# Will this change to a Trainium2 kernel pass its check?

The kernel runs 3 model parts in a row (pythia410, gru, glmedge) on the 8 cores of one Trainium2 chip. It is written with Tile and Bass and kept as a source tree under src/, which a build step joins into one file. The check builds it, runs it in the instruction-level simulator with the race detector on, and compares the outputs with a reference. The source before the change passes.

## The change

~~~diff
--- a/src/gru/mlp.py
+++ b/src/gru/mlp.py
@@ -8,7 +8,7 @@
     pe.wait(m.h_in[s1], *m.wo_in)
     done = pe.mark(chain(pe, bank.f32(s1 - s0, B), [(m.wo[:, i, :], m.hT[:, s0 + 1:s1 + 1, i, :]) for i in range(KT)]))
     x, x1 = odd.rearrange("p c t -> p (c t)")[:, cols], m.x1[:, 0:n]
-    dve.wait(done, v.ready)
+    dve.wait(done, v.ready, m.x1_free)
     a = dve.mark(dve.eng.scalar_tensor_tensor(m.x1h[:, cols], bank.f32(n), v.f32("g_b_o"), x, op0=ALU.add, op1=ALU.add))
     b = dve.mark(dve.eng.scalar_tensor_tensor(x1, bank.f32(n), v.f32("g_b_o"), x, op0=ALU.add, op1=ALU.add))
     bank.free = (b,)
@@ -46,6 +46,7 @@
     root.free = (r,)
     dve.wait(r, done)
     a = dve.mark(dve.eng.tensor_tensor(out, out, m.x1[:, 0:n].unsqueeze(1).to_broadcast([P, 2, n]), op=ALU.mult))
+    m.x1_free = a
     act.wait(a, m.hid_sent)
     for u in range(2):
         ins = act.eng.activation(m.hid[:, u * n:u * n + n], out[:, u, :], ACT.Relu, bias=m.bup[:, u:u + 1])
--- a/src/gru/plan.py
+++ b/src/gru/plan.py
@@ -13,6 +13,6 @@
     t, end = arena.table("g", table(), at)
     m = SimpleNamespace(**t)
     m.bank_free, m.sent, m.state_in, m.th_free, m.h_in = [None] * 2, [None] * 2, None, None, {}
-    m.hid_sent, m.rows_sent, m.x1_in, m.turn = None, (), {}, 0
+    m.hid_sent, m.x1_free, m.rows_sent, m.x1_in, m.turn = None, None, (), {}, 0
     return m, end
 
--- a/src/schedule.py
+++ b/src/schedule.py
@@ -96,16 +96,18 @@
             yield from steps.step(w.L, w.g, w.X, s)
 def gru_rows(w):
     L, g, k, ring = w.L, w.g, w.k, w.ring
+    def enter(s0, s1):
+        yield from g_mlp.project(L, g, w.v, ring, w.X, w.p.odd, s0, s1)
+        yield from g_mlp.center(L, g, k, ring, s0, s1)
+    yield from enter(*GROUPS[0])
     for n, (s0, s1) in enumerate(GROUPS):
-        if n < 3:
-            yield from g_mlp.project(L, g, w.v, ring, w.X, w.p.odd, s0, s1)
-        yield from g_mlp.center(L, g, k, ring, s0, s1)
         yield from g_mlp.widen(L, g, k, ring, w.X, s0, s1)
-        if n == 2:
-            yield from g_mlp.project(L, g, w.v, ring, w.X, w.p.odd, *GROUPS[3])
+        if n in (1, 2):
+            yield from enter(*GROUPS[n + 1])
         yield from g_mlp.narrow(L, g, k, ring, w.X, w.Q, w.y1d[n], s0, s1)
         if n == 0:
             yield from g_mlp.first(L, g, k, ring, w.X, w.e.yg[:])
+            yield from enter(*GROUPS[1])
 def glm_keys(w):
     for q in range(6):
         yield from e_prepare.keys(w.L, w.e, w.k, w.ring, q)
@@ -149,17 +151,17 @@
     ("NPNPN FF N TTTP FF UUUU POL FFFF X L",
      "FLO BB F BBBB UU FF BBBBB UUX L BBBBBBBBB",
      "FFFF O F BB F BBBB UU FF C BBBBB UUC KKLL BBBBBBBBB",
-     "X FFFFFFFF GGGGG FC BB F M L BBBBBBBB FF GGRT UU BBBB O BCUU GGG BBBB R GG BBBBB X L",
-     "RR FFFFFFFF R GG BB BBBB C K BBBB K BBBB LL RRR BC BBBB GGGGG BBBBB R",
-     "FF RR UU KK RFF GG C UU"),
-    ("AC E FFF E FFF E EE RR GGGGG EEEEE B BBBBBB FFFFFF R BB E GG EE RR E E B BBBBBB L R E BB B EE R BBBB BBBBB R",),
-    ("R EEE R R W R CC W",),
+     "X FFFFFFFF GGGGG FC BB F M L BBBBBBBB FF GGRT UU BBBB CO B GGG BBBB R GG BBBBB UUX L",
+     "RR FFFFFFFF R GG BB K BBBB C BBBB K BBBB C B R BBBBBBBBB",
+     "GGGGG LL RR FF KK C FF U R GG UUU"),
+    ("AC E R FFF R E GGGGG RR FFF E EE B EEEEE BBBBBB FFFFFF R GG E BB R EE B RR E L E BBBBBB RR",),
+    ("E BB B BBBB EE BBBBB R R R R EEE R CC W",),
     ("R",),
 )
 def parts(w):
     chains = dict(P=prepares(w), N=norms(w.L, w.p, w.k, w.ring), F=fronts(w), U=ups(w), X=spreads(w), B=backs(w), C=close(w), T=late_sends(w), O=others(w), G=gru_steps(w), R=gru_rows(w), W=fillers(w), A=tables(w),
                   M=g_prepare.mlp(w.L, w.g, w.v, w.ring), K=glm_keys(w), E=glm(w), L=later_loads(w))
-    rows = [*w.y0d[0:3], w.y1d[0]], [w.y0d[3], *w.y1d[1:3]], [w.y0d[4], w.y2d], [w.y1d[3]]
+    rows = [*w.y0d[0:3], w.y1d[0]], [w.y0d[3], w.y1d[1]], [w.y0d[4], w.y1d[2], w.y2d], [w.y1d[3]]
     begin(w)
     for lines, done in zip(ORDER, rows, strict=True):
         play(chains, *lines)
~~~

## Review

The change moves project and center of group 2 and center of group 3 ahead of the preceding narrow and adds m.x1_free. What do the functions in src/gru/mlp.py read, write and wait for?

~~~text
$ cat -n src/gru/mlp.py | sed -n '1,80p'
1	from src.common.names import ACT, ALU, P
2	from src.common.norms import inverse_root
3	from src.common.pe import chain, turn
4	from src.gru.config import B, EPS, KT
5	def project(L, m, v, ring, X, odd, s0, s1):
6	    pe, dve, n, cols = L.pe, L.dve, (s1 - s0) * B, slice(s0 * B, s1 * B)
7	    bank = ring.take(pe)
8	    pe.wait(m.h_in[s1], *m.wo_in)
9	    done = pe.mark(chain(pe, bank.f32(s1 - s0, B), [(m.wo[:, i, :], m.hT[:, s0 + 1:s1 + 1, i, :]) for i in range(KT)]))
10	    x, x1 = odd.rearrange("p c t -> p (c t)")[:, cols], m.x1[:, 0:n]
11	    dve.wait(done, v.ready)
12	    a = dve.mark(dve.eng.scalar_tensor_tensor(m.x1h[:, cols], bank.f32(n), v.f32("g_b_o"), x, op0=ALU.add, op1=ALU.add))
13	    b = dve.mark(dve.eng.scalar_tensor_tensor(x1, bank.f32(n), v.f32("g_b_o"), x, op0=ALU.add, op1=ALU.add))
14	    bank.free = (b,)
15	    dve.wait(b)
16	    m.x1_in[s0] = dve.mark(dve.eng.tensor_tensor(m.x1l[:, cols], x1, m.x1h[:, cols], op=ALU.subtract))
17	    m.xa_in, _ = X.x1.gather(m.xa[:, :, 0:n], m.x1h[:, cols], "R p t -> S p R t", a)
18	    yield 8 * (0.004 + n * 0.00047)
19	def center(L, m, k, ring, s0, s1):
20	    pe, act, dve, n = L.pe, L.act, L.dve, (s1 - s0) * B
21	    bank = ring.take(pe)
22	    pe.wait(m.xa_in, k.rest)
23	    a = pe.mark(chain(pe, bank.f32(n), [(k.avg[:], m.xa[:, i, 0:n]) for i in range(KT)]))
24	    dve.wait(a)
25	    m.c_in = []
26	    for half in (slice(0, KT // 2), slice(KT // 2, KT)):
27	        c = m.cc[:, half, 0:n]
28	        m.c_in.append(dve.mark(dve.eng.tensor_tensor(c, m.xa[:, half, 0:n], bank.f32(n).unsqueeze(1).to_broadcast([P, KT // 2, n]), op=ALU.subtract)))
29	        act.wait(m.c_in[-1])
30	        m.sq_in = act.mark(act.eng.square(m.sq[:, half, 0:n], c))
31	    bank.free = (m.c_in[-1],)
32	    yield 8 * (0.004 + n * 0.00047)
33	def widen(L, m, k, ring, X, s0, s1):
34	    pe, act, dve, n = L.pe, L.act, L.dve, (s1 - s0) * B
35	    bank = ring.take(pe)
36	    pe.wait(*m.c_in, *m.wup_ready)
37	    out = bank.f32(2, n)
38	    for u in range(2):
39	        ins = chain(pe, out[:, u, :], [(m.wup[:, i, u * P:(u + 1) * P], m.cc[:, i, 0:n]) for i in range(KT)])
40	    done = pe.mark(ins)
41	    yield 16 * (0.004 + n * 0.00047)
42	    pe.wait(m.sq_in)
43	    root, r = yield from inverse_root(L, k, ring, [m.sq[:, i, :] for i in range(KT)], n, EPS, m.rs)
44	    act.wait(r, m.x1_in[s0])
45	    r = act.mark(act.eng.copy(m.x1[:, 0:n], root.f32(n)))
46	    root.free = (r,)
47	    dve.wait(r, done)
48	    a = dve.mark(dve.eng.tensor_tensor(out, out, m.x1[:, 0:n].unsqueeze(1).to_broadcast([P, 2, n]), op=ALU.mult))
49	    act.wait(a, m.hid_sent)
50	    for u in range(2):
51	        ins = act.eng.activation(m.hid[:, u * n:u * n + n], out[:, u, :], ACT.Relu, bias=m.bup[:, u:u + 1])
52	    a = act.mark(ins)
53	    bank.free = (a,)
54	    m.turn = 1 - m.turn
55	    m.hg_in, m.hid_sent = X.hid.gather(m.hg[:, m.turn, :, 0:2 * n], m.hid[:, 0:2 * n], "R p x -> S p R x", a)
56	    yield n * 0.0022
57	def narrow(L, m, k, ring, X, Q, y1d, s0, s1):
58	    pe, act, n = L.pe, L.act, (s1 - s0) * B
59	    blocks = [(at, min(P, n - at)) for at in range(0, n, P)]
60	    bank, hg = ring.take(pe), m.hg[:, m.turn]
61	    out = [bank.f32(2, P)[0:rows, j, :] for j, (_, rows) in enumerate(blocks)]
62	    pe.wait(m.x1_in[s0], m.brow_in, k.ready, *m.wdn_in)
63	    for j, (at, rows) in enumerate(blocks):
64	        t = slice(s0 * B + at, s0 * B + at + rows)
65	        chain(pe, out[j], [(k.ones[0:1, 0:rows], m.brow[:]), (m.x1h[:, t], k.ident[:]), (m.x1l[:, t], k.ident[:])], first=(j == 0), last=False)
66	    pe.wait(m.hg_in)
67	    for j, (at, rows) in reversed(list(enumerate(blocks))):
68	        a = pe.mark(chain(pe, out[j], [(hg[:, i // 2, i % 2 * n + at:i % 2 * n + at + rows], m.wdn[:, i, :]) for i in range(2 * KT)], first=False, last=(j == 0)))
69	    act.wait(a, *m.rows_sent)
70	    for j, (_, rows) in enumerate(blocks):
71	        m.y1_in = act.mark(act.eng.copy(m.rows[0:rows, j, :], out[j]))
72	    bank.free = (m.y1_in,)
73	    m.rows_sent = []
74	    for j, (at, rows) in enumerate(blocks):
75	        dst, src = y1d[at:at + rows, :].rearrange("p (r c) -> p r c", c=P), m.rows[0:rows, j, :]
76	        m.rows_sent += [Q.store(dst[:, 0, :], src, m.y1_in), X.first.send(("y1", "y1b")[j], lambda rank, dst=dst: dst[:, rank, :], src, m.y1_in)]
77	    yield len(blocks) * 16 * 0.066
78	def first(L, m, k, ring, X, yg):
79	    pe, dve = L.pe, L.dve
80	    bank = ring.take(pe)
~~~

The lines show xa filled by X.x1.gather in project and read in center, and cc, sq and x1 shared by all groups. Hazards: xa overwritten by a peer, x1 overwritten, rows not stored. What do the chains of src/schedule.py hold?

~~~text
$ cat -n src/schedule.py | sed -n '1,78p'
1	from src.common import consts
2	from src.common.weave import play
3	from src.glmedge import attend as e_attend
4	from src.glmedge import loads as e_loads
5	from src.glmedge import prepare as e_prepare
6	from src.glmedge import project as e_project
7	from src.glmedge.output import output
8	from src.gru import loads as g_loads
9	from src.gru import mlp as g_mlp
10	from src.gru import prepare as g_prepare
11	from src.gru import steps
12	from src.gru.config import GROUPS
13	from src.pythia410 import attend, loads, prepare
14	from src.pythia410.down import down
15	from src.pythia410.ln import first, norm, norms, send, spread, warm
16	from src.pythia410.qkv import qkv
17	from src.pythia410.total import total
18	from src.pythia410.up import table, up
19	def first_loads(w):
20	    p, S, Q = w.p, w.S, w.Q
21	    loads.vectors(p, S, w.pi, 0)
22	    loads.biases(p, S, w.pi)
23	    loads.angles(p, S, w.pi)
24	    loads.first_tokens(p, Q, w.pi)
25	    loads.qkv_weights(p, Q, w.pi)
26	def begin(w):
27	    L, S, Q, k, p, ring = w.L, w.S, w.Q, w.k, w.p, w.ring
28	    loads.own_tokens(p, S, w.pi, w.pid)
29	    loads.up_weights(p, S, w.pi)
30	    loads.vectors(p, S, w.pi, 1)
31	    table(L, p, k)
32	    p.warmed = warm(L, ring, 7, p.xin[:, 1, 0:128], p.xin[:, 1, 0:512], *p.x_in[1])
33	    norm(L, p, k, 0)
34	    consts.rest(L, k)
35	    first(L, p, k, ring, 0)
36	def prepares(w):
37	    L, k, p, ring = w.L, w.k, w.p, w.ring
38	    prepare.qkv(L, p, k, ring)
39	    yield 0.0
40	    prepare.angles(L, p, k, ring)
41	    yield 0.0
42	    prepare.up(L, p, ring)
43	    yield 0.0
44	    prepare.constants(L, p, k)
45	    yield 0.0
46	def others(w):
47	    L, k, v, g, e = w.L, w.k, w.v, w.g, w.e
48	    g_loads.vectors(v, w.S, w.gi, w.pid)
49	    e_loads.vectors(v, w.S, w.ei)
50	    yield 0.0
51	    e_prepare.tables(L, e)
52	    e_loads.angles(e, w.S, w.ei)
53	    yield 0.0
54	    v.turn(L, w.ring.take(L.pe), k.ident, k.ready)
55	    yield from g_prepare.state(L, g, v, k, w.ring)
56	    yield from e_prepare.rotation(L, e, k)
57	def fronts(w):
58	    L, p, k, ring = w.L, w.p, w.k, w.ring
59	    for c in range(5):
60	        yield from qkv(L, p, k, ring, c)
61	        for t in (2 * c, 2 * c + 1):
62	            yield from attend.peaks(L, p, k, ring, t)
63	def spreads(w):
64	    for c in range(1, 5):
65	        yield from spread(w.L, w.p, c)
66	def ups(w):
67	    for c in range(5):
68	        yield from up(w.L, w.p, w.k, w.ring, c)
69	def tables(w):
70	    table(w.L, w.p, w.k)
71	    yield 0.0
72	def fillers(w):
73	    while True:
74	        warm(w.L, w.ring, 2, w.k.ident[:], w.k.wide[:], w.k.rest)
75	        yield 0.5
76	def backs(w):
77	    L, p, k, ring = w.L, w.p, w.k, w.ring
78	    stages = (attend.shift, attend.weights, attend.mix)
~~~

The project and center functions share xa, cc, sq and x1 among groups. The remaining lines of src/schedule.py hold gru_rows and ORDER. Which letter stands at which place before the change?

~~~text
$ cat -n src/schedule.py | sed -n '79,158p'
79	    for c in range(5):
80	        ts = (2 * c, 2 * c + 1)
81	        for f, t in [(f, t) for f in stages for t in ts] if c < 4 else [(f, t) for t in ts for f in stages]:
82	            yield from f(L, p, k, ring, t)
83	        yield from attend.turn_mix(L, p, k, ring, c)
84	        yield from down(L, p, ring, w.X, c)
85	def late_sends(w):
86	    for c in range(1, 5):
87	        send(w.p, w.X, c, w.p.recv_in[0] if c == 4 else None)
88	        yield 0.0
89	def close(w):
90	    for c in range(5):
91	        yield from total(w.L, w.p, w.k, w.ring, w.X, w.Q, c, w.y0d)
92	def gru_steps(w):
93	    for c in range(4):
94	        yield from steps.drive(w.L, w.g, w.k, w.p.xg, w.p.xg_in, c)
95	        for s in (2 * c, 2 * c + 1):
96	            yield from steps.step(w.L, w.g, w.X, s)
97	def gru_rows(w):
98	    L, g, k, ring = w.L, w.g, w.k, w.ring
99	    for n, (s0, s1) in enumerate(GROUPS):
100	        if n < 3:
101	            yield from g_mlp.project(L, g, w.v, ring, w.X, w.p.odd, s0, s1)
102	        yield from g_mlp.center(L, g, k, ring, s0, s1)
103	        yield from g_mlp.widen(L, g, k, ring, w.X, s0, s1)
104	        if n == 2:
105	            yield from g_mlp.project(L, g, w.v, ring, w.X, w.p.odd, *GROUPS[3])
106	        yield from g_mlp.narrow(L, g, k, ring, w.X, w.Q, w.y1d[n], s0, s1)
107	        if n == 0:
108	            yield from g_mlp.first(L, g, k, ring, w.X, w.e.yg[:])
109	def glm_keys(w):
110	    for q in range(6):
111	        yield from e_prepare.keys(w.L, w.e, w.k, w.ring, q)
112	def glm(w):
113	    L, e, k, ring = w.L, w.e, w.k, w.ring
114	    yield from e_project.rms(L, e, w.v, k, ring, w.pid, w.g.yg_in)
115	    yield from e_project.project(L, e, ring)
116	    yield from e_project.rotate(L, e, k, ring)
117	    yield from e_attend.scores(L, e, k, ring)
118	    yield from e_attend.soft(L, e, k, ring)
119	    yield from e_attend.mix(L, e, ring, w.X)
120	    yield from output(L, e, k, ring, w.X, w.Q, w.pid, w.y2d)
121	def later_loads(w):
122	    S, p, g, e = w.S, w.p, w.g, w.e
123	    S.longest, S.ahead = 512, 8
124	    S.lane.wait(p.land_in[1])
125	    loads.down_weights(p, S, w.pi)
126	    yield 0.0
127	    g_loads.recurrent(g, S, w.gi, w.pid)
128	    yield 0.0
129	    loads.columns(p, S, w.pi, w.pid)
130	    for q in range(2):
131	        e_loads.keys(e, S, w.ei, q)
132	    yield 0.0
133	    g_loads.mlp(g, S, w.gi)
134	    yield 0.0
135	    S.ahead = 3
136	    for q in range(2, 6):
137	        e_loads.keys(e, S, w.ei, q)
138	        yield 0.0
139	        if q == 3:
140	            S.lane.wait(p.xg_in[1])
141	            e_loads.kv_weights(e, S, w.ei)
142	            e_loads.values(e, S, w.ei)
143	            yield 0.0
144	            e_loads.q_weights(e, S, w.ei, *p.xT_in[4], p.xT_done[3])
145	            yield 0.0
146	    e_loads.out_weights(e, S, w.ei, p.xT_done[4])
147	    yield 0.0
148	ORDER = (
149	    ("NPNPN FF N TTTP FF UUUU POL FFFF X L",
150	     "FLO BB F BBBB UU FF BBBBB UUX L BBBBBBBBB",
151	     "FFFF O F BB F BBBB UU FF C BBBBB UUC KKLL BBBBBBBBB",
152	     "X FFFFFFFF GGGGG FC BB F M L BBBBBBBB FF GGRT UU BBBB O BCUU GGG BBBB R GG BBBBB X L",
153	     "RR FFFFFFFF R GG BB BBBB C K BBBB K BBBB LL RRR BC BBBB GGGGG BBBBB R",
154	     "FF RR UU KK RFF GG C UU"),
155	    ("AC E FFF E FFF E EE RR GGGGG EEEEE B BBBBBB FFFFFF R BB E GG EE RR E E B BBBBBB L R E BB B EE R BBBB BBBBB R",),
156	    ("R EEE R R W R CC W",),
157	    ("R",),
158	)
~~~

Line 2 of src/schedule.py imports play from src/common/weave. What does play do with each letter, with a space, and with a chain whose generator has ended or still has steps left?

~~~text
$ cat -n src/common/weave.py | sed -n '1,40p'
1	def run(*stages):
2	    for s in stages:
3	        for _ in s:
4	            pass
5	def play(chains, *lines):
6	    for letter in "".join(lines).replace(" ", ""):
7	        if next(chains[letter], None) is None:
8	            raise ValueError(f"no piece of {letter} is left")
~~~

Project sends through X.x1.gather and widen through X.hid.gather. Where is gather defined, and where do xa and these exchanges appear?

~~~text
$ grep -rnE 'gather|\.x1\b|X\.first|\.hid\b|xa_in|xa\b' src
src/main.py:75:            w.X.first.settle()
src/gru/mlp.py:10:    x, x1 = odd.rearrange("p c t -> p (c t)")[:, cols], m.x1[:, 0:n]
src/gru/mlp.py:17:    m.xa_in, _ = X.x1.gather(m.xa[:, :, 0:n], m.x1h[:, cols], "R p t -> S p R t", a)
src/gru/mlp.py:22:    pe.wait(m.xa_in, k.rest)
src/gru/mlp.py:23:    a = pe.mark(chain(pe, bank.f32(n), [(k.avg[:], m.xa[:, i, 0:n]) for i in range(KT)]))
src/gru/mlp.py:28:        m.c_in.append(dve.mark(dve.eng.tensor_tensor(c, m.xa[:, half, 0:n], bank.f32(n).unsqueeze(1).to_broadcast([P, KT // 2, n]), op=ALU.subtract)))
src/gru/mlp.py:45:    r = act.mark(act.eng.copy(m.x1[:, 0:n], root.f32(n)))
src/gru/mlp.py:48:    a = dve.mark(dve.eng.tensor_tensor(out, out, m.x1[:, 0:n].unsqueeze(1).to_broadcast([P, 2, n]), op=ALU.mult))
src/gru/mlp.py:51:        ins = act.eng.activation(m.hid[:, u * n:u * n + n], out[:, u, :], ACT.Relu, bias=m.bup[:, u:u + 1])
src/gru/mlp.py:55:    m.hg_in, m.hid_sent = X.hid.gather(m.hg[:, m.turn, :, 0:2 * n], m.hid[:, 0:2 * n], "R p x -> S p R x", a)
src/gru/mlp.py:76:        m.rows_sent += [Q.store(dst[:, 0, :], src, m.y1_in), X.first.send(("y1", "y1b")[j], lambda rank, dst=dst: dst[:, rank, :], src, m.y1_in)]
src/gru/mlp.py:86:    m.yg_in, _ = X.yg.gather(yg, m.yT[:], "R p t -> S p R t", a)
src/gru/plan.py:9:            ("x1h", (P, STEPS * B), BF16), ("x1l", (P, STEPS * B), BF16), ("xa", (P, KT, MOST), BF16), ("cc", (P, KT, MOST), BF16),
src/gru/steps.py:39:    m.h_in[s + 1], m.sent[s % 2] = X.state.gather(m.hT[:, s + 1], m.mine[:, s % 2, :], "R p t -> S p R t", out)
src/common/exchange.py:6:    def gather(self, dst, src, pattern, *after):
src/pythia410/down.py:12:            ins = chain(pe, s[:, a, :], [(m.wo[:, cols], m.mixT[:, r, :])] + [(m.wdn[:, i, cols], m.hid[:, r, i, :]) for i in range(4)])
src/pythia410/total.py:17:        m.xg_in[c], m.odd_sent = X.odd.gather(m.xg[:, :, c * P:(c + 1) * P], m.odd[:, c, :], "R p t -> S p R t", o)
src/pythia410/total.py:33:    m.rows_sent = Q.store(dst[:, :, 0, :], m.rowsT[:], r), X.first.send("y0", lambda rank: dst[:, :, rank, :], m.rowsT[:], r)
src/pythia410/ln.py:51:    m.land_in[c], _ = X.xhat.gather(m.land[:, c % 3], m.xs[:, c - 1], "R p k t -> S p R k t", m.xs_in[c], *after)
src/pythia410/up.py:14:        m.hid_in[c] = act.mark(act.eng.activation(m.hid[:, c % 2, h, :], bank.f32(CH), ACT.Gelu_apprx_tanh, bias=m.bup[:, h:h + 1]))
src/glmedge/output.py:27:    m.y2_sent = Q.store(dst[:, 0, :], m.y2b[:], a), X.first.send("y2", lambda rank: dst[:, rank, :], m.y2b[:], a)
src/glmedge/attend.py:72:    m.mixg_in, m.mixb_sent = X.mix.gather(m.mixg[:], m.mixb[:].rearrange("p g b -> p (g b)"), "R p x -> S p R x", a)
~~~

Line 6 of src/common/exchange.py defines gather; play raises when a chain is spent and leaves unplayed pieces out. What does gather wait for, which semaphore counts arrivals, and does any turn or token protect xa in the receiver?

~~~text
$ cat -n src/common/exchange.py | sed -n '1,60p'
1	class Channel:
2	    def __init__(self, tc, lanes, name, depth=2):
3	        self.pool, self.depth, self.k = lanes.pool, depth, 0
4	        self.arrive = [tc.alloc_semaphore(f"{name}_arrive{i}") for i in range(depth)]
5	        self.sent = [tc.alloc_semaphore(f"{name}_sent{i}") for i in range(depth)]
6	    def gather(self, dst, src, pattern, *after):
7	        return self._send(dst, src, dict(repeat=pattern), after)
8	    def swap(self, dst, src, pattern, *after):
9	        return self._send(dst, src, dict(rearrange=pattern), after)
10	    def _send(self, dst, src, how, after):
11	        g, (turn, i) = self.pool.eng, divmod(self.k, self.depth)
12	        self.k += 1
13	        self.pool.wait(*after)
14	        ins = g.remote_dma_broadcast_einops(dst, src, remote_sem=self.arrive[i], local_sem=self.sent[i], **how)
15	        return (self.arrive[i], 16 * (turn + 1)), (self.sent[i], g.remote_dma_broadcast_local_sem_inc * (turn + 1))
16	    def settle(self, lane):
17	        inc = self.pool.eng.remote_dma_broadcast_local_sem_inc
18	        for i in range(min(self.k, self.depth)):
19	            turns = (self.k - i - 1) // self.depth + 1
20	            lane.wait((self.sent[i], inc * turns), (self.arrive[i], 16 * turns))
21	def hello(tc, lanes):
22	    heard, told = tc.alloc_semaphore("hello"), tc.alloc_semaphore("hello_told")
23	    ins = lanes.pool.eng.remote_sem_update_broadcast(heard, told)
24	    return (heard, ins.ins.remote_sem_inc()), (told, ins.ins.local_sem_inc())
~~~

No token guards xa in a receiver, so a peer must be held back by its own waits. What are GROUPS, STEPS, B and MOST, and who uses them?

~~~text
$ grep -rnE 'GROUPS|STEPS|MOST|^B\b|KT\b.*=|EPS.*=' src/gru
src/gru/config.py:2:STEPS, B, KT = 8, 64, 8
src/gru/config.py:3:GROUPS = ((0, 1), (1, 3), (3, 6), (6, 8))
src/gru/config.py:4:MOST = 192
src/gru/config.py:5:EPS = 1e-5
src/gru/mlp.py:28:        m.c_in.append(dve.mark(dve.eng.tensor_tensor(c, m.xa[:, half, 0:n], bank.f32(n).unsqueeze(1).to_broadcast([P, KT // 2, n]), op=ALU.subtract)))
src/gru/mlp.py:68:        a = pe.mark(chain(pe, out[j], [(hg[:, i // 2, i % 2 * n + at:i % 2 * n + at + rows], m.wdn[:, i, :]) for i in range(2 * KT)], first=False, last=(j == 0)))
src/gru/plan.py:3:from src.gru.config import B, KT, MOST, STEPS
src/gru/plan.py:7:            ("wdn", (P, 2 * KT, P), BF16), ("bcol", (P, 3, B), BF16), ("h0", (B, 9, P), BF16), ("hT", (P, STEPS + 1, KT, B), BF16),
src/gru/plan.py:9:            ("x1h", (P, STEPS * B), BF16), ("x1l", (P, STEPS * B), BF16), ("xa", (P, KT, MOST), BF16), ("cc", (P, KT, MOST), BF16),
src/gru/plan.py:10:            ("sq", (P, KT, MOST), BF16), ("x1", (P, MOST), F32), ("rs", (P, 2), F32), ("hid", (P, 2 * MOST), BF16), ("hg", (P, 2, CORES, 2 * MOST), BF16),
~~~

Channel.gather returns (arrive, 16 per turn); narrow waits for hg_in on PE. A peer's step can hold project back through h_in. Which engines run drive and step, how many pieces does each yield, and what does the state gather wait for?

~~~text
$ cat -n src/gru/steps.py | sed -n '1,60p'
1	from src.common.names import ACT, ALU
2	from src.gru.config import B, KT
3	def drive(L, m, k, xg, xg_in, c):
4	    pe, bank = L.pe, m.banks[c % 2]
5	    pe.wait(xg_in[c], m.bank_free[c % 2], m.bcol_in, *m.win_in, k.ready)
6	    n = 2 * B
7	    bias = m.bcol[:].unsqueeze(2).to_broadcast([128, 3, 2, B])
8	    pe.eng.matmul(bank.f32(3, 2, B), k.ident[:], bias, start=True, stop=False)
9	    for g in range(3):
10	        for i in range(KT):
11	            pe.eng.matmul(bank.f32(4, n)[:, g, :], m.win[:, i, g, :], xg[:, i, c * n:(c + 1) * n], start=False, stop=(g == 2 and i == KT - 1))
12	        yield 0.6
13	def step(L, m, X, s):
14	    pe, act, dve = L.pe, L.act, L.dve
15	    c, e, q = s // 2, dve.eng, m.banks[s // 2 % 2].f32(4, 2, B)[:, :, s % 2, :]
16	    pe.wait(m.h_in[s], *m.wbk_in)
17	    for g in range(3):
18	        for i in range(KT):
19	            ins = pe.eng.matmul(q[:, (0, 1, 3)[g], :], m.wbk[:, i, g, :], m.hT[:, s, i, :], start=False, stop=False, skip_group_check=True)
20	    done = pe.mark(ins)
21	    yield 0.8
22	    act.wait(done, m.th_free)
23	    t = act.mark(act.eng.activation(m.th[:].rearrange("p (a b) -> p a b", a=2), q[:, 0:2, :], ACT.Tanh, scale=0.5))
24	    dve.wait(t)
25	    a = dve.mark(e.scalar_tensor_tensor(m.rb[:], m.th[:, 0:B], 1.0, q[:, 3, :], op0=ALU.add, op1=ALU.mult))
26	    dve.wait(a)
27	    m.bank_free[c % 2] = a = dve.mark(e.scalar_tensor_tensor(m.rb[:], m.rb[:], 0.5, q[:, 2, :], op0=ALU.mult, op1=ALU.add))
28	    act.wait(a)
29	    n = act.mark(act.eng.activation(m.nt[:], m.rb[:], ACT.Tanh))
30	    z = dve.mark(e.tensor_scalar(m.z[:], m.th[:, B:2 * B], 0.5, 0.5, op0=ALU.mult, op1=ALU.add))
31	    dve.wait(z)
32	    m.th_free = dve.mark(e.tensor_scalar(m.u[:], m.z[:], -1.0, 1.0, op0=ALU.mult, op1=ALU.add))
33	    v = dve.mark(e.tensor_tensor(m.v[:], m.z[:], m.state[:], op=ALU.mult))
34	    dve.wait(n, m.th_free)
35	    w = dve.mark(e.tensor_tensor(m.w[:], m.nt[:], m.u[:], op=ALU.mult))
36	    dve.wait(w, v, m.sent[s % 2])
37	    out = dve.mark(e.tensor_tensor(m.mine[:, s % 2, :], m.w[:], m.v[:], op=ALU.add))
38	    dve.mark(e.tensor_tensor(m.state[:], m.w[:], m.v[:], op=ALU.add))
39	    m.h_in[s + 1], m.sent[s % 2] = X.state.gather(m.hT[:, s + 1], m.mine[:, s % 2, :], "R p t -> S p R t", out)
40	    yield 0.0
~~~

Narrow is lines 57 to 77 of src/gru/mlp.py; first starts at line 78 and was cut after line 80. What does first wait for, and how many pieces does it yield?

~~~text
$ cat -n src/gru/mlp.py | sed -n '78,95p'
78	def first(L, m, k, ring, X, yg):
79	    pe, dve = L.pe, L.dve
80	    bank = ring.take(pe)
81	    pe.wait(m.y1_in)
82	    a = pe.mark(turn(pe, bank.bf16(m.rows.dtype, B), m.rows[0:B, 0, :], k.ident))
83	    dve.wait(a)
84	    a = dve.mark(dve.eng.tensor_copy(m.yT[:], bank.bf16(m.rows.dtype, 48)))
85	    bank.free = (a,)
86	    m.yg_in, _ = X.yg.gather(yg, m.yT[:], "R p t -> S p R t", a)
87	    m.rows_sent.append(a)
88	    yield 0.07
~~~

The config lines gave groups of 1, 2, 3 and 2 steps with B 64; the lines of src/gru/steps.py gave drive three pieces and each step two. The widen function yields from inverse_root, whose piece count decides which letter R is which stage; src/gru/mlp.py line 2 imports it from src/common/norms. How many pieces does inverse_root yield, and which bank does it return?

~~~text
$ cat -n src/common/norms.py | sed -n '1,50p'
1	from src.common.names import ALU, P
2	from src.common.pe import chain
3	def power(L, k, col, v, eps):
4	    dve, pool, n = L.dve, L.pool, v.shape[0]
5	    a = dve.mark(dve.eng.tensor_scalar(col, v, eps, None, op0=ALU.add))
6	    pool.wait(k.ready, a)
7	    return pool.mark(pool.eng.tensor_tensor(col, col, k.power[0:n, :], op=ALU.pow))
8	def inverse_root(L, k, ring, tiles, n, eps, col):
9	    pe, blocks = L.pe, [(at, min(P, n - at)) for at in range(0, n, P)]
10	    bank = ring.take(pe)
11	    v = [bank.f32(2)[0:rows, j:j + 1] for j, (_, rows) in enumerate(blocks)]
12	    for (at, rows), out in zip(blocks, v):
13	        ins = chain(pe, out, [(t[:, at:at + rows], k.avg[:, 0:1]) for t in tiles])
14	    L.dve.wait(pe.mark(ins))
15	    done = [power(L, k, col[0:rows, j:j + 1], v[j], eps) for j, (_, rows) in enumerate(blocks)]
16	    yield 0.3
17	    pe.wait(*done, k.wide_in)
18	    for j, (at, rows) in enumerate(blocks):
19	        ins = pe.eng.matmul(bank.f32(n)[:, at:at + rows], col[0:rows, j:j + 1].to_broadcast([rows, P]), k.ident32[0:rows, 0:rows], start=True, stop=True)
20	    return bank, pe.mark(ins)
~~~

The lines showed that inverse_root adds one yield, so widen gives three pieces. Gates for xa of groups 2 and 3 are h_in[6] and h_in[8]. The C letters move too: what does total send, wait for and yield?

~~~text
$ cat -n src/pythia410/total.py | sed -n '1,60p'
1	from src.common.names import ACT, ALU, BF16, CORES, P
2	from src.common.pe import turn
3	from src.pythia410.config import CH
4	def total(L, m, k, ring, X, Q, c, y0d):
5	    pe, act, dve = L.pe, L.act, L.dve
6	    bank = ring.take(pe)
7	    s = bank.f32(CH)
8	    pe.wait(m.xc_in, m.recv_in[c])
9	    for j in range(2):
10	        pe.eng.matmul(s[:, j * P:(j + 1) * P], m.xc[:, 2 * c + j, :], k.ident[:], start=(j == 0), stop=False)
11	    for i in range(CORES):
12	        ins = pe.eng.matmul(s, k.ident[:], m.recv[:, i, :], start=False, stop=(i == CORES - 1))
13	    a = pe.mark(ins)
14	    if c < 4:
15	        dve.wait(a)
16	        o = dve.mark(dve.eng.tensor_scalar(m.odd[:, c, :], s[:, 1:CH:2], m.bout[:], None, op0=ALU.add))
17	        m.xg_in[c], m.odd_sent = X.odd.gather(m.xg[:, :, c * P:(c + 1) * P], m.odd[:, c, :], "R p t -> S p R t", o)
18	        act.wait(o)
19	    act.wait(a, m.y_read)
20	    y = act.mark(act.eng.activation(m.y0T[:], s, ACT.Identity, bias=m.bout[:]))
21	    bank.free = (y,)
22	    yield 1.1
23	    bank = ring.take(pe)
24	    pe.wait(y)
25	    out = bank.bf16(BF16, 2, P)
26	    for j in range(2):
27	        ins = turn(pe, out[:, j, :], m.y0T[:, j * P:(j + 1) * P], k.ident)
28	    m.y_read = b = pe.mark(ins)
29	    act.wait(b, *m.rows_sent)
30	    r = act.mark(act.eng.copy(m.rowsT[:], out))
31	    bank.free = (r,)
32	    dst = y0d[c].rearrange("(j p) (r c) -> p j r c", p=P, c=P)
33	    m.rows_sent = Q.store(dst[:, :, 0, :], m.rowsT[:], r), X.first.send("y0", lambda rank: dst[:, :, rank, :], m.rowsT[:], r)
34	    yield 0.13
~~~

Backs ends each c with down, which swaps partial sums; the second C letter in line 4 of part 0 now stands before the B that it followed. What does down send on X.part, what does it wait for, and how many pieces does it yield?

~~~text
$ cat -n src/pythia410/down.py | sed -n '1,50p'
1	from src.common.names import CORES, P
2	from src.common.pe import chain
3	from src.pythia410.config import CH
4	def down(L, m, ring, X, c):
5	    pe, act, r = L.pe, L.act, c % 2
6	    for dd in range(CORES // 2):
7	        bank = ring.take(pe)
8	        s = bank.f32(2, CH)
9	        pe.wait(m.mixT_in[c], m.hid_in[c], *m.wdn_in)
10	        for a in range(2):
11	            cols = slice((2 * dd + a) * P, (2 * dd + a + 1) * P)
12	            ins = chain(pe, s[:, a, :], [(m.wo[:, cols], m.mixT[:, r, :])] + [(m.wdn[:, i, cols], m.hid[:, r, i, :]) for i in range(4)])
13	            if a == 0:
14	                yield 0.62
15	        b = pe.mark(ins)
16	        act.wait(b, m.part_sent, m.cs_in)
17	        m.part_in[c] = act.mark(act.eng.copy(m.part[:, 2 * dd:2 * dd + 2, :], s))
18	        bank.free = (m.part_in[c],)
19	        yield 0.62
20	    m.mixT_free[r] = m.hid_free[r] = b
21	    m.recv_in[c], m.part_sent = X.part.swap(m.recv[:], m.part[:], "R p S t -> S p R t", m.part_in[c], m.xg_in.get(c - 1))
22	    yield 0.0
~~~

The lines showed swap gated by xg_in of the c before, and down yielding nine pieces. Does the changed kernel pass its check?

## Verdict

1. Project 2, center 2 and center 3 move before the preceding narrow, x1 gets a wait, letters and row lists move. R keeps 25 pieces; narrow 1 is R15 in part 1, narrow 2 is R21 in part 2, as rows lists.
2. Heaviest risk: gather has no token, so a peer's group 2 may overwrite xa while center 1 reads. Before, narrow 1's hg_in stood ahead. Now project 2 (R13) waits for h_in[6], sent by G21, placed after center 1 (R9) in part 0; step's DVE output follows those DVE reads. Project 3 (R19) waits for h_in[8], sent by G28, after center 2 (R14). Closed.
3. cc, sq and x1: each enter follows the whole preceding widen, whose dve.wait(r, done) covers ACT and PE; x1_free is an earlier DVE mark. hg: narrow 1 (R15) precedes project 3, hence any peer's widen 3, and m.turn, set at R12, next changes at R18. Closed.
4. recv: swap 4, now in part 2, finds xg_in[3] from C7 in part 0; C9 and C10 follow. Closed.

Forecast: passes.

## The check

~~~text
tile_stack_pythia410_gru_glmedge.py: 40 modules, 1375 lines
Relative error of output 0 in the simulator: 3.566e-03
Relative error of output 1 in the simulator: 4.819e-03
Relative error of output 2 in the simulator: 5.914e-03
1 passed
~~~

## What the pass rests on

The check passed with three relative errors below 6e-3, so the verdict held. The wait on h_in[6] orders a peer's group 2 write into xa after center 1 because of the letters R GG in part 0. Which lines of docs name the race detector?

~~~text
$ grep -rnE '[Rr]ace detect|RaceCondition|happens.before|vector clock' docs
(library or docs, not printed)
~~~

Three lines of part 0 hold R GG; the one meant is in its last line. Which lines of src wait on state arrivals, hg_in, xg_in or yg_in?

~~~text
$ grep -rnE 'h_in\[|hg_in|xg_in|yg_in|mixg_in|recv_in|land_in|R GG' src
src/gru/mlp.py:8:    pe.wait(m.h_in[s1], *m.wo_in)
src/gru/mlp.py:56:    m.hg_in, m.hid_sent = X.hid.gather(m.hg[:, m.turn, :, 0:2 * n], m.hid[:, 0:2 * n], "R p x -> S p R x", a)
src/gru/mlp.py:67:    pe.wait(m.hg_in)
src/gru/mlp.py:87:    m.yg_in, _ = X.yg.gather(yg, m.yT[:], "R p t -> S p R t", a)
src/gru/steps.py:3:def drive(L, m, k, xg, xg_in, c):
src/gru/steps.py:5:    pe.wait(xg_in[c], m.bank_free[c % 2], m.bcol_in, *m.win_in, k.ready)
src/gru/steps.py:16:    pe.wait(m.h_in[s], *m.wbk_in)
src/gru/steps.py:39:    m.h_in[s + 1], m.sent[s % 2] = X.state.gather(m.hT[:, s + 1], m.mine[:, s % 2, :], "R p t -> S p R t", out)
src/gru/prepare.py:19:    m.h_in[0] = dve.mark(dve.eng.tensor_copy(m.hT[:, 0], out[:, 0:8, :]))
src/gru/prepare.py:20:    bank.free = (m.h_in[0],)
src/schedule.py:87:        send(w.p, w.X, c, w.p.recv_in[0] if c == 4 else None)
src/schedule.py:94:        yield from steps.drive(w.L, w.g, w.k, w.p.xg, w.p.xg_in, c)
src/schedule.py:116:    yield from e_project.rms(L, e, w.v, k, ring, w.pid, w.g.yg_in)
src/schedule.py:126:    S.lane.wait(p.land_in[1])
src/schedule.py:142:            S.lane.wait(p.xg_in[1])
src/schedule.py:154:     "X FFFFFFFF GGGGG FC BB F M L BBBBBBBB FF GGRT UU BBBB CO B GGG BBBB R GG BBBBB UUX L",
src/schedule.py:155:     "RR FFFFFFFF R GG BB K BBBB C BBBB K BBBB C B R BBBBBBBBB",
src/schedule.py:156:     "GGGGG LL RR FF KK C FF U R GG UUU"),
src/schedule.py:157:    ("AC E R FFF R E GGGGG RR FFF E EE B EEEEE BBBBBB FFFFFF R GG E BB R EE B RR E L E BBBBBB RR",),
src/pythia410/down.py:21:    m.recv_in[c], m.part_sent = X.part.swap(m.recv[:], m.part[:], "R p S t -> S p R t", m.part_in[c], m.xg_in.get(c - 1))
src/pythia410/total.py:8:    pe.wait(m.xc_in, m.recv_in[c])
src/pythia410/total.py:17:        m.xg_in[c], m.odd_sent = X.odd.gather(m.xg[:, :, c * P:(c + 1) * P], m.odd[:, c, :], "R p t -> S p R t", o)
src/pythia410/plan.py:23:    m.xh_in, m.xh_done, m.x_in, m.xs_in, m.land_in, m.xT_in, m.xT_done, m.vec_in = {}, {}, {}, {}, {}, {0: [None] * 2}, {}, {}
src/pythia410/plan.py:26:    m.part_in, m.part_sent, m.mix_in, m.recv_in, m.y_read, m.rows_sent, m.xg_in = {}, None, {}, {}, None, (), {}
src/pythia410/ln.py:15:    m.xh_in[j] = dve.mark(e.tensor_scalar(x, x, m.mv[:, j, 0:1], m.rs[:, j:j + 1], op0=ALU.subtract, op1=ALU.mult))
src/pythia410/ln.py:18:    pe.wait(m.xh_in[j], k.ready)
src/pythia410/ln.py:51:    m.land_in[c], _ = X.xhat.gather(m.land[:, c % 3], m.xs[:, c - 1], "R p k t -> S p R k t", m.xs_in[c], *after)
src/pythia410/ln.py:54:    dve.wait(m.land_in[c], m.xT_done.get(c - 2))
src/glmedge/output.py:8:    pe.wait(m.mixg_in, *m.wo_in)
src/glmedge/project.py:5:def rms(L, m, v, k, ring, pid, yg_in):
src/glmedge/project.py:7:    act.wait(yg_in)
src/glmedge/attend.py:72:    m.mixg_in, m.mixb_sent = X.mix.gather(m.mixg[:], m.mixb[:].rearrange("p g b -> p (g b)"), "R p x -> S p R x", a)
~~~

The src lines show R GG in line 156 of src/schedule.py, with h_in waited for in project and step. What does the check report when G20 and G21 come before center 1?

The order R GG at the end of part 0 puts step 5, whose state gather raises h_in[6], behind center 1 on every core. Project 2 of a peer waits for h_in[6] on PE before it gathers group 2 into the one xa buffer, so that wait proves that center 1 has read xa. With GG R the state leaves before center 1 reads, and h_in[7] is first waited for by step 7, after center 2. Nothing then orders a peer's write into xa behind the reads of center 1, which should give a data race.

~~~diff
--- a/src/schedule.py
+++ b/src/schedule.py
@@ -153,7 +153,7 @@
      "FFFF O F BB F BBBB UU FF C BBBBB UUC KKLL BBBBBBBBB",
      "X FFFFFFFF GGGGG FC BB F M L BBBBBBBB FF GGRT UU BBBB CO B GGG BBBB R GG BBBBB UUX L",
      "RR FFFFFFFF R GG BB K BBBB C BBBB K BBBB C B R BBBBBBBBB",
-     "GGGGG LL RR FF KK C FF U R GG UUU"),
+     "GGGGG LL RR FF KK C FF U GG R UUU"),
     ("AC E R FFF R E GGGGG RR FFF E EE B EEEEE BBBBBB FFFFFF R GG E BB R EE B RR E L E BBBBBB RR",),
     ("E BB B BBBB EE BBBBB R R R R EEE R CC W",),
     ("R",),
~~~

The build should succeed, and the run should stop with a RaceCondition on g_xa between a peer's gather of group 2 and a read of g_xa by center 1, on PE or DVE; likely no deadlock and no SemaphoreRace.

~~~text
tile_stack_pythia410_gru_glmedge.py: 40 modules, 1375 lines
E   concourse.bass_interp.WorkerRaceCondition: Worker process crashed during simulation: 2 (exit code 1), 3 (exit code 1), 4 (exit code 1), 5 (exit code 1), 6 (exit code 1), 7 (exit code 1), 8 (exit code 1)
E   Worker 2 raised bass_rust.RaceCondition: Multi-core race on timed_kernel/g_xa_164: prior op issued by core 1, current op issued by core 6 (detected on core 1)
E   WRITE(timed_kernel/g_xa_164) without proper synchronization with prior op READ(timed_kernel/g_xa_164) which is core 1 PE instruction #1119, but this WRITE is only synchronized with core 1 PE instructions through #1112.
E   Prior Instruction I-6610 :  PE Matmult out=[dt.float32@bank5_set:[[512, 128], [1, 128]]] in=[dt.bfloat16@timed_kernel/g_xa_164_set+1152:[[1536, 128], [1, 128]], dt.bfloat16@timed_kernel/k_avg_96_set:[[128, 128], [1, 128]]] start_tensor_calc=False stop_tensor_calc=False tile_size=(128, 128) tile_position=(0, 0)  layer=timed_kernel
E   Current Instruction I-8458 :  PL RemoteDMABroadcastHostgenTriggerAnt wait:S[lane_dve]>=191 out=[dt.bfloat16@timed_kernel/g_xa_164_set:[[1536, 128], [1, 1536]]] in=[dt.bfloat16@timed_kernel/g_x1h_162_set+192:[[512, 128], [1, 192]]] contiguous_bytes=384 remote_sem=162 remote_sem_name=x1_arrive0 local_sem_update=SyncUpdate(sync_type='semaphore', id=164, ant_name='x1_sent0', update_mode='sem-add-imm', update_value=16, update_reg=None) src_stride_d=0 src_stride_i=262144 src_stride_j=0 dst_stride_s=384 dst_stride_i=262144 dst_stride_j=0 dim_i=128 dim_j=1 dst_shared=False cce=0 cce_dtype=0 replica_group_size=8 port_peer_only=False  layer=timed_kernel
E   Prior READ AP: PhysicalAccessPattern(ap=[[1536, 128], [1, 128]], offset=1152, dtype=dt.bfloat16, dynamic_ap_info=None, memref='timed_kernel/g_xa_164', memsetref='timed_kernel/g_xa_164_set', shape_register=None, bass_ap=None)
E   Current WRITE AP: PhysicalAccessPattern(ap=[[1536, 128], [1, 192]], offset=1152, dtype=dt.bfloat16, dynamic_ap_info=None, memref='timed_kernel/g_xa_164', memsetref='timed_kernel/g_xa_164_set', shape_register=None, bass_ap=None)
E   Shadow view of prior READ:1256
E   Shadow view of current WRITE:1477
E   Prior Instruction Traceback:
E     File "test_sim_stack_pythia410_gru_glmedge.py", line 1161, in test_tile_stack_pythia410_gru_glmedge
E       _rtest()
E     File "test_sim_stack_pythia410_gru_glmedge.py", line 867, in test_tile_stack_pythia410_gru_glmedge
E       _ret = tile_stack_pythia410_gru_glmedge_kernel(tc, ins, outs)
E     File "src/main.py:44, in tile_stack_pythia410_gru_glmedge_kernel
E       store(tc, w, schedule__parts(w), tensors)
E     File "src/main.py:65, in store
E       rows = next(parts)
E     File "src/schedule.py:167, in schedule__parts
E       common_weave__play(chains, *lines)
E     File "src/common/weave.py:7, in common_weave__play
E       if next(chains[letter], None) is None:
E     File "src/schedule.py:110, in schedule__gru_rows
E       yield from enter(*gru_config__GROUPS[1])
E     File "src/schedule.py:101, in enter
E       yield from gru_mlp__center(L, g, k, ring, s0, s1)
E     File "src/gru/mlp.py:23, in gru_mlp__center
E       a = pe.mark(common_pe__chain(pe, bank.f32(n), [(k.avg[:], m.xa[:, i, 0:n]) for i in range(gru_config__KT)]))
E     File "src/common/pe.py:3, in common_pe__chain
E       ins = pe.eng.matmul(out, w, x, start=(first and i == 0), stop=(last and i == len(pairs) - 1))
E   Current Instruction Traceback:
E     File "test_sim_stack_pythia410_gru_glmedge.py", line 1161, in test_tile_stack_pythia410_gru_glmedge
E       _rtest()
E     File "test_sim_stack_pythia410_gru_glmedge.py", line 867, in test_tile_stack_pythia410_gru_glmedge
E       _ret = tile_stack_pythia410_gru_glmedge_kernel(tc, ins, outs)
E     File "src/main.py:44, in tile_stack_pythia410_gru_glmedge_kernel
E       store(tc, w, schedule__parts(w), tensors)
E     File "src/main.py:65, in store
E       rows = next(parts)
E     File "src/schedule.py:167, in schedule__parts
...
E       ins = g.remote_dma_broadcast_einops(dst, src, remote_sem=self.arrive[i], local_sem=self.sent[i], **how)
E     File "concourse/bass.py", line 830, in remote_dma_broadcast_einops
E   (The other workers' errors are in this exception's `raised`, and on stderr.)
1 failed
~~~

## Why

In src/gru/mlp.py, center reads the single tile g_xa, and a peer's next X.x1.gather overwrites it. The change plays project 2 before narrow 1's wait on hg_in. PE's wait on h_in[6], which comes before project 2's gather, still orders the write: R GG in the last line of part 0 of ORDER puts center 1 before step 5, which sends that state. With GG R there, the run stopped with a RaceCondition on g_xa between center 1's matmul on core 1 and core 6's group 2 gather. The runs do not isolate h_in[8] for group 3, nor m.x1_free.

In these runs, g_xa held where a peer's next gather followed a wait on something each core sent after its own preceding center, and raced where the awaited state left before that center.

Read before the verdict: src/gru/mlp.py:1-80, src/schedule.py:1-78, src/schedule.py:79-158, src/common/weave.py:1-40, src/common/exchange.py:1-60, src/gru/steps.py:1-60, src/gru/mlp.py:78-95, src/common/norms.py:1-50, src/pythia410/total.py:1-60, src/pythia410/down.py:1-50.
